# Will this change to a Trainium2 kernel pass its check?

The kernel runs 3 model parts in a row (gpt2xl, stablelm, starcoder3) on the 8 cores of one Trainium2 chip. It is written with Tile and Bass and kept as a source tree under src/, which a build step joins into one file. The check builds it, runs it in the instruction-level simulator with the race detector on, and compares the outputs with a reference. The source before the change passes.

## The change

~~~diff
--- a/src/common/exchange.py
+++ b/src/common/exchange.py
@@ -15,19 +15,21 @@
         sem = self.slot()
         inc = sum(self.cc.remote_dma_broadcast_einops(out, src, remote_sem=sem, sizes=sizes, **{kind: pattern}) for out, src in sends)
         self.cc.wait_inc(sem, inc, acquire=[out for out, _ in sends])
-    def to_rank0(self, out, src):
+    def to_rank0(self, out, *parts):
         cc, sem, m = self.cc, self.slot(), self.m
         peers = [get_cc_xor_peer_info(rank, rank) for rank in range(1, 8)]
         for arm in m.tc.SwitchCoreId([mybir.EngineType.Pool], n=256):
             rank = arm.logical % 8
             if rank:
                 peer = get_cc_xor_peer_info(arm.logical, rank, node_id_4=arm.node_id_4)
-                cc.remote_dma(out[rank], src, remote_sem=sem, pid=peer.peer_pid, routing_id=peer.peer_routing_id,
-                              dma_engine_mask=peer.peer_dma_mask)
+                for at, src in parts:
+                    cc.remote_dma(out[rank, at:at + src.shape[0]], src, remote_sem=sem, pid=peer.peer_pid,
+                                  routing_id=peer.peer_routing_id, dma_engine_mask=peer.peer_dma_mask)
             else:
                 cc.wait_entry_barrier(synchronizes=[out])
-                cc.wait_inc(sem, sum(p.peer_dma_mask.bit_count() for p in peers), acquire=[out[1:8]])
-        m.nc.sync.dma_start(out[0], src)
+                cc.wait_inc(sem, len(parts) * sum(p.peer_dma_mask.bit_count() for p in peers), acquire=[out[1:8]])
+        for at, src in parts:
+            m.nc.sync.dma_start(out[0, at:at + src.shape[0]], src)
 def opened(m, outs, sems):
     return m.tc.collective(replica_groups=CHIP, sems=sems, shared_outs=outs)
 
--- a/src/gpt2xl/config.py
+++ b/src/gpt2xl/config.py
@@ -6,11 +6,13 @@
 FF = 800
 FT = 7
 CHUNKS = [(n * 400, 400) for n in range(4)]
-OCHUNKS = [(0, 448), (448, 448), (896, 448), (1344, 256)]
-ROWS = 96
+ROWS = 112
+HALVES = (slice(0, 48), slice(64, 112))
 CUT = 7
 def place(b):
-    return (b - 2) % 6
+    return (b + 3) % 6
+def row(b):
+    return 16 * place(b) + 16 * (place(b) // 3)
 def krows(k):
     return min(128, D - 128 * k)
 def frows(f):
--- a/src/gpt2xl/exchanges.py
+++ b/src/gpt2xl/exchanges.py
@@ -1,20 +1,16 @@
 from src.gpt2xl import config as c
 def scatter_mix(m, x, half):
-    for blocks in ((0, 2), (2, 3)) if not half else ((0, 3),):
-        lo = 16 * c.place(3 * half + blocks[0])
-        hi = lo + 16 * (blocks[1] - blocks[0])
-        x.scatter("R (S a) i f -> S (i a) R f", (m.mixown[lo:hi, :, :], m.mix[half][:, blocks[0]:blocks[1], :]))
-def gather_h2(m, x):
-    for dst, src in zip(m.h2T, (m.h2own[:, 1, 0:c.CUT], m.h2own[:, 1, c.CUT:], m.h2own[:, 0])):
+    x.scatter("R (S a) i f -> S (i a) R f", (m.mixown[c.HALVES[1 - half]], m.mix[half]))
+def gather_h2(m, x, half):
+    own = m.h2own[half]
+    for dst, src in ((m.h2T[0], own[:, 0:c.CUT]), (m.h2T[1], own[:, c.CUT:])) if half else ((m.h2T[2], own),):
         x.gather("R p f -> S p R f", (dst.rearrange("p r k t -> p r (k t)"), src.rearrange("p k t -> p (k t)")))
 def scatter_part(m, x, b):
     x.scatter("R (S a) n -> S (R a) n", (m.recv[b], m.part[b % 2]))
-ROWS = ((64, (0, 1)), (0, (2, 3, 4, 5)))
 def send_y0(m, x, n):
-    lo, blocks = ROWS[n]
-    x.to_rank0(m.y0all[n], m.y0[lo:lo + 16 * len(blocks), :])
+    x.to_rank0(m.y0all[n], *(((0, m.y0[96:112, :]), (16, m.y0[0:48, :])) if n else ((0, m.y0[64:96, :]),)))
 def store_y0(m, n):
-    for i, b in enumerate(ROWS[n][1]):
+    for i, b in enumerate(((0, 1), (2, 3, 4, 5))[n]):
         m.nc.sync.dma_start(m.outs[0][128 * b:128 * b + 128, :].rearrange("(r a) n -> r a n", r=8), m.y0all[n][:, 16 * i:16 * i + 16, :],
                             cond=m.pid == 0, max_dma_last_dim=1600)
 
--- a/src/gpt2xl/finish.py
+++ b/src/gpt2xl/finish.py
@@ -4,7 +4,7 @@
 from src.gpt2xl import config as c
 ALU = mybir.AluOpType
 def run(m, s, blocks, banks, chunks, after=None):
-    lo, n = 16 * c.place(blocks[0]), 16 * len(blocks)
+    lo, n = c.row(blocks[0]), 16 * len(blocks)
     for i in range(0, len(chunks), 2):
         pair, use = chunks[i:i + 2], [banks[(i + g) % len(banks)] for g in range(2)]
         chains = [[(rows_of(m, 16 * j, n), m.recv[b][:, a:a + size]) for j, b in enumerate(blocks)] for a, size in pair]
--- a/src/gpt2xl/front.py
+++ b/src/gpt2xl/front.py
@@ -1,5 +1,6 @@
 from src.common import consts, warm
 from src.common.lines import section
+from src.gpt2xl import config as c
 from src.gpt2xl import head24, loads, norm1, pads, qkv, vectors
 ORDER = ("S0 S1 C0 S2 T0 C1 S3 T1 V0 C2 S4 T2 v0 V1 C3 S5 T3 v1 V2 C4 A0 v2 T4 C5 S6 A1 T5 C6 A2 T6 "
          "V3 v3 L V4 v4 B0 l V5 v5 B1 B2").split()
@@ -40,7 +41,7 @@
                     loads.out(m, s, centred[4], centred[5])
                     loads.mlp(m, s)
             elif step == "T6":
-                turned[b] = head24.turn(m, s, centred[b], m.xhat[0][0:96, :], m.bank[0:2], g_a)
+                turned[b] = head24.turn(m, s, centred[b], m.xhat[0][0:c.ROWS, :], m.bank[0:2], g_a)
             elif step[0] == "T":
                 turned[b], xhat_free[b] = norm1.turn(m, s, b, centred[b], g_a)
                 if b == 0:
--- a/src/gpt2xl/head24.py
+++ b/src/gpt2xl/head24.py
@@ -7,12 +7,13 @@
 ACT = mybir.ActivationFunctionType
 ALU = mybir.AluOpType
 AX = mybir.AxisListType
+N = c.ROWS
 def turn(m, s, mark, xhat, banks, cols):
     gains, biases = columns(m, 0, 13)
     ps = flip.transposes(m, s, xhat, [(128 * k, c.krows(k)) for k in range(c.KT)], banks, 8, mark)
     return flip.scaled(m, s, ps, lambda k: m.hTown[0:c.krows(k), k, :], gains, biases, cols, first=m.act)
 def project(m, s, bank, bias, *ready):
-    ps = bank.f32[0:96, 0:192]
+    ps = bank.f32[0:N, 0:192]
     mark = gemm.chain(m, s, ps, bank, [(m.hTown[:, k, :], m.w24[:, k, :]) for k in range(c.KT)], *ready)
     m.dve.wait(mark, bias)
     mark = m.dve.tick(m.nc.vector.tensor_tensor(m.qkv24, ps, m.b24, ALU.add))
@@ -20,25 +21,27 @@
     s.last(m.dve, m.qkv24, m.b24, bank.f32)
     return mark
 def split(m, s, bank, ready):
-    ps = bank.bf16[0:64, 0:192]
+    ps = bank.bf16[0:64, 0:2 * N]
     m.pe.wait(ready, *bank.freed)
     for i in range(2):
-        inst = m.nc.tensor.transpose(ps[:, 96 * i:96 * i + 96], m.qkv24[:, 64 * i:64 * i + 64], m.ident[0:96, 0:96])
+        inst = m.nc.tensor.transpose(ps[:, N * i:N * i + N], m.qkv24[:, 64 * i:64 * i + 64], m.ident[0:N, 0:N])
     mark = m.pe.tick(inst)
     s.last(m.pe, m.qkv24, m.ident, bank.f32)
-    flip.copied(m, s, m.act, m.kT24, ps[:, 96:192], mark, bank)
-    flip.copied(m, s, m.act, m.qT24[0:64, :], ps[:, 0:96], mark, bank)
+    flip.copied(m, s, m.act, m.kT24, ps[:, N:2 * N], mark, bank)
+    flip.copied(m, s, m.act, m.qT24[0:64, :], ps[:, 0:N], mark, bank)
 def gather(m, x):
     x.gather("R p t -> S p R t", (m.K24[0:64, :, :], m.kT24))
     x.gather("R p e -> S p R e", (m.V24[:, :, 0:64], m.qkv24[:, 128:192]))
 def load_tables(m, s):
-    own = np.array([128 * ((p + 2) % 6) + a for p in range(6) for a in range(16)], np.float32)
+    own = np.full(N, 1e6, np.float32)
+    for b in range(c.BLOCKS):
+        own[c.row(b):c.row(b) + 16] = 128 * b + np.arange(16)
     core = 16 * np.arange(8, dtype=np.float32)
     data = ((core[:, None] + own[None, :]).reshape(-1), (own[None, :] - core[:, None]).reshape(-1), own, core)
     keys, queries, rows, index = (m.nc.inline_tensor(t, name) for t, name in zip(data, ("t_keys", "t_queries", "t_rows", "t_core")))
-    marks = [m.stream.load(s, dst, [(dst, t[0:768][None, :].partition_broadcast(96))]) for dst, t in zip(m.tables, (keys, queries))]
-    marks.append(m.stream.load(s, m.bounds[0], [(m.bounds[0], rows[0:96][:, None])]))
-    marks.append(m.stream.load(s, m.bounds[1], [(m.bounds[1], index[bass.ds(m.pid, 1)][None, :].partition_broadcast(96))]))
+    marks = [m.stream.load(s, dst, [(dst, t[0:8 * N][None, :].partition_broadcast(N))]) for dst, t in zip(m.tables, (keys, queries))]
+    marks.append(m.stream.load(s, m.bounds[0], [(m.bounds[0], rows[0:N][:, None])]))
+    marks.append(m.stream.load(s, m.bounds[1], [(m.bounds[1], index[bass.ds(m.pid, 1)][None, :].partition_broadcast(N))]))
     return marks
 def masks(m, s, ready):
     g = m.nc.gpsimd
@@ -50,19 +53,19 @@
         m.pool.tick(g.tensor_scalar(m.masks24[i], m.tables[i], m.bounds[2 + i], NEVER, beyond, ALU.mult))
     s.last(m.pool, *m.bounds, *m.tables, *m.masks24)
 def attend(m, s, banks):
-    nc, one = m.nc, m.ident[0:96, 0:96]
+    nc, one, wide = m.nc, m.ident[0:N, 0:N], 4 * N
     marks = []
     for n in range(2):
-        ps = banks[n].f32[0:96, 0:384]
+        ps = banks[n].f32[0:N, 0:wide]
         m.pe.wait(*banks[n].freed)
         nc.tensor.matmul(ps, m.qT24, m.K24[:, 4 * n:4 * n + 4, :], start=True, stop=False)
-        m.dve.wait(m.pe.tick(nc.tensor.matmul(ps, one, m.masks24[0][:, 384 * n:384 * n + 384], start=False, stop=True)))
+        m.dve.wait(m.pe.tick(nc.tensor.matmul(ps, one, m.masks24[0][:, wide * n:wide * n + wide], start=False, stop=True)))
         marks.append(m.dve.tick(nc.vector.tensor_reduce(m.mx24[:, n:n + 1], ps, AX.X, ALU.max)))
         banks[n].freed = (marks[-1],)
     m.dve.wait(marks[-1])
     mark = m.dve.tick(nc.vector.tensor_reduce(m.negm24, m.mx24, AX.X, ALU.max, negate=True))
     s.last(m.dve, m.mx24, m.negm24, banks[0].f32, banks[1].f32)
-    row = banks[4].bf16[0:1, 512:608]
+    row = banks[4].bf16[0:1, 512:512 + N]
     m.pe.wait(mark, *banks[4].freed)
     m.act.wait(m.pe.tick(nc.tensor.transpose(row, m.negm24, one)))
     row = m.act.tick(nc.scalar.copy(m.qT24[64:65, :], row))
@@ -72,14 +75,14 @@
         bank = banks[2 + n]
         m.pe.wait(*bank.freed)
         for r in range(4):
-            nc.tensor.matmul(bank.f32[0:96, 96 * r:96 * r + 96], m.K24[:, 4 * n + r, :], m.qT24, start=not r, stop=False, skip_group_check=True)
-        mask = m.masks24[1][:, 384 * n:384 * n + 384]
-        m.act.wait(m.pe.tick(nc.tensor.matmul(bank.f32[0:96, 0:384], one, mask, start=False, stop=True, skip_group_check=True)))
+            nc.tensor.matmul(bank.f32[0:N, N * r:N * r + N], m.K24[:, 4 * n + r, :], m.qT24, start=not r, stop=False, skip_group_check=True)
+        mask = m.masks24[1][:, wide * n:wide * n + wide]
+        m.act.wait(m.pe.tick(nc.tensor.matmul(bank.f32[0:N, 0:wide], one, mask, start=False, stop=True, skip_group_check=True)))
         out = m.P24[:, 4 * n:4 * n + 4, :].rearrange("p r t -> p (r t)")
-        exps.append(m.act.tick(nc.scalar.activation(out, bank.f32[0:96, 0:384], ACT.Exp, scale=0.125)))
+        exps.append(m.act.tick(nc.scalar.activation(out, bank.f32[0:N, 0:wide], ACT.Exp, scale=0.125)))
         bank.freed = (exps[-1],)
     s.last(m.act, m.qT24, m.P24, *(b.f32 for b in banks[2:5]))
-    ps = banks[4].f32[0:96, 0:65]
+    ps = banks[4].f32[0:N, 0:65]
     m.pe.wait(*exps)
     for r in range(8):
         inst = nc.tensor.matmul(ps, m.P24[:, r, :], m.V24[:, r, :], start=r == 0, stop=r == 7)
--- a/src/gpt2xl/loads.py
+++ b/src/gpt2xl/loads.py
@@ -15,9 +15,10 @@
     return columns(m, s, m.wv, [(0, "w_v", 0, 192)])
 def head24(m, s):
     w = columns(m, s, m.w24, [(64 * i, name, 1536, 64) for i, name in enumerate(("w_q", "w_k", "w_v"))])
-    parts = [(m.xown[16 * c.place(b):16 * c.place(b) + 16, :], m.ins["gpt2xl_x"][bass.ds(m.pid * 16 + 128 * b, 16), :]) for b in range(c.BLOCKS)]
+    todo = [(c.row(b), b) for b in range(c.BLOCKS)] + [(48, 0)]
+    parts = [(m.xown[to:to + 16, :], m.ins["gpt2xl_x"][bass.ds(m.pid * 16 + 128 * b, 16), :]) for to, b in todo]
     x = m.stream.load(s, m.xown, parts)
-    parts = [(m.b24[:, 64 * i:64 * i + 64], m.ins["gpt2xl_" + name][1536:1600][None, :].partition_broadcast(96))
+    parts = [(m.b24[:, 64 * i:64 * i + 64], m.ins["gpt2xl_" + name][1536:1600][None, :].partition_broadcast(c.ROWS))
              for i, name in enumerate(("b_q", "b_k", "b_v"))]
     return w, x, m.stream.load(s, m.b24, parts)
 def out(m, s, *after):
@@ -28,7 +29,7 @@
     m.stream.load(s, m.wdn, tiled(m.wdn, w[0:768, :]))
     m.stream.load(s, m.wdn6, [(m.wdn6[32 * n:32 * n + 32, :], w[768:800, 400 * n:400 * n + 400]) for n in range(4)])
 def bias_out(m, s):
-    m.stream.load(s, m.rowb, [(m.rowb, m.ins["gpt2xl_b_o"][None, :].partition_broadcast(96))])
+    m.stream.load(s, m.rowb, [(m.rowb, m.ins["gpt2xl_b_o"][None, :].partition_broadcast(c.ROWS))])
 def bias_down(m, s):
-    m.stream.load(s, m.rowd, [(m.rowd, m.ins["gpt2xl_b_down"][None, :].partition_broadcast(96))])
+    m.stream.load(s, m.rowd, [(m.rowd, m.ins["gpt2xl_b_down"][None, :].partition_broadcast(c.ROWS))])
 
--- a/src/gpt2xl/norm2.py
+++ b/src/gpt2xl/norm2.py
@@ -4,19 +4,21 @@
 from src.gpt2xl.norm1 import columns
 ALU = mybir.AluOpType
 CUT = 900
-def run(m, s, stats_mark, banks):
-    st, mv = m.st[0][0:c.ROWS, :, :], m.mv[0][0:c.ROWS, :]
-    mark = norm.aggregate(m, s, st, mv, 4, stats_mark)
-    root, mark = norm.scales(m, s, mv, c.EPS, mark)
-    ready = [norm.centred(m, s, line, m.xhat2[:, a:b], m.xres[:, a:b], mv, one)
-             for line, a, b, one in ((m.dve, 0, CUT, root), (m.act, CUT, c.D, mark))]
-    m.pool.wait(mark)
-    pad = m.pool.tick(m.nc.gpsimd.memset(m.h2own[64:128, :, 12, :], 0.0))
-    s.last(m.pool, m.h2own)
+def pad(m, s):
+    m.pool.settle()
+    for t in m.h2own:
+        mark = m.pool.tick(m.nc.gpsimd.memset(t[64:128, 12, :], 0.0))
+    s.last(m.pool, *m.h2own)
+    return mark
+def centre(m, s, half, mark):
+    rows = c.HALVES[half]
+    st, mv, out, x = (t[rows] for t in (m.st[half], m.mv[half], m.xhat2, m.xres))
+    root, mark = norm.scales(m, s, mv, c.EPS, norm.aggregate(m, s, st, mv, 4, mark))
+    return [norm.centred(m, s, line, out[:, a:b], x[:, a:b], mv, one) for line, a, b, one in ((m.dve, 0, CUT, root), (m.act, CUT, c.D, mark))]
+def turn(m, s, half, banks, *ready):
     gains, biases = columns(m, 30, 43)
-    ps = flip.transposes(m, s, m.xhat2, [(128 * k, c.krows(k)) for k in range(c.KT)], banks, 9, *ready)
-    ps = [(t.rearrange("p (h t) -> p h t", h=2), mark, bank) for t, mark, bank in ps]
-    flip.scaled(m, s, ps, lambda k: m.h2own[0:c.krows(k), :, k, :], gains, biases, pad)
+    ps = flip.transposes(m, s, m.xhat2[c.HALVES[half]], [(128 * k, c.krows(k)) for k in range(c.KT)], banks, 7, *ready)
+    flip.scaled(m, s, ps, lambda k: m.h2own[half][0:c.krows(k), k, :], gains, biases)
 def with_bias(m, s):
     m.pool.settle()
     mark = m.pool.tick(m.nc.gpsimd.tensor_tensor(m.xres, m.xres, m.rowd, ALU.add))
--- a/src/gpt2xl/plan.py
+++ b/src/gpt2xl/plan.py
@@ -1,4 +1,4 @@
-from src.common.arena import F32
+from src.common.arena import BF16, F32
 from src.gpt2xl import config as c
 def place(m):
     p = m.arena.place
@@ -13,24 +13,24 @@
     m.xhat = [p(f"centred{i}", "F", 3072 + 3200 * i, [128, c.D]) for i in range(3)]
     m.PT = [p(f"PT{i}", "F", 7680 + 4608 * i, [128, 6, c.HALF]) for i in range(2)]
     m.mix = [p(f"mix{h}", "F", 16896 + 1536 * h, [128, 3, 192]) for h in range(2)]
-    m.mixown = p("mixown", "F", 0, [96, 8, 192])
-    m.mixT = p("mixT", "F", 4096, [128, c.KT, 96])
-    m.xhat2 = p("xhat2", "F", 7680, [96, c.D])
-    m.h2own = p("h2own", "F", 10880, [128, 2, c.KT, 48])
+    m.mixown = p("mixown", "F", 0, [c.ROWS, 8, 192])
+    m.mixT = [p(f"mixT{h}", "F", 4096 + 1248 * h, [128, c.KT, 48]) for h in range(2)]
+    m.xhat2 = p("xhat2", "F", 7680, [c.ROWS, c.D])
+    m.h2own = [p(f"h2own{h}", "F", 10880 + 1248 * h, [128, c.KT, 48]) for h in range(2)]
     m.part = [p(f"part{i}", "F", 4736 + 3200 * i, [128, c.D]) for i in range(2)]
     m.QT = [p(f"QT{h}", "G", 2304 * h, [128, c.SLOTS, c.HALF]) for h in range(2)]
     m.KTr = [p(f"KTr{h}", "G", 4608 + 2304 * h, [128, c.SLOTS, c.HALF]) for h in range(2)]
     m.V = p("V", "G", 9216, [128, c.BLOCKS, c.SLOTS, 65])
     m.hid = [p(f"hid{h}", "G", 5376 * h, [128, 6, c.HALF]) for h in range(2)]
     m.hid6 = [p(f"hid6{h}", "G", 5376 * h + 4608, [128, c.HALF]) for h in range(2)]
-    m.y0 = p("y0own", "G", 10752, [96, c.D])
-    m.xres = p("xres", "H", 0, [96, c.D], F32)
+    m.y0 = p("y0own", "G", 10752, [c.ROWS, c.D])
+    m.xres = p("xres", "H", 0, [c.ROWS, c.D], F32)
     m.wo = p("wo", "A", 0, [128, c.KT, c.D])
     m.wup = p("wup", "B", 0, [128, c.KT, c.FF])
     m.wdn = p("wdn", "B", 21504, [128, 6, c.D])
     m.wdn6 = p("wdn6", "B", 40704, [128, 400])
     m.wup6 = p("wup6", "F", 13408, [128, c.KT, 128])
-    m.rowd = p("rowd", "G", 10752, [96, c.D])
+    m.rowd = p("rowd", "G", 10752, [c.ROWS, c.D])
     m.stage1 = p("stage1", "H", 0, [26, 128])
     m.stage1b = p("stage1b", "H", 256, [3, 128])
     m.stage1c = p("stage1c", "H", 512, [33, 128])
@@ -42,21 +42,23 @@
     m.bv = p("bv", "K", 2528, [128, 192])
     last_head(m, p)
 def last_head(m, p):
-    m.xown = p("xown", "C", 0, [96, c.D])
-    m.rowb = p("rowb", "C", 3200, [96, c.D])
-    m.hTown = p("hTown", "C", 6400, [128, c.KT, 96])
-    m.b24 = p("b24", "C", 8896, [96, 192])
-    m.qkv24 = p("qkv24", "C", 9280, [96, 192])
-    m.kT24 = p("kT24", "C", 9664, [64, 96])
-    m.tables = [p(f"table{i}", "C", 9856 + 3072 * i, [96, 768], F32) for i in range(2)]
-    m.bounds = [p(f"bound{i}", "C", 16000 + 32 * i, [96, 1], F32) for i in range(4)]
-    m.masks24 = [p(f"mask24{i}", "C", 16128 + 1536 * i, [96, 768]) for i in range(2)]
-    m.K24 = p("K24", "C", 19200, [128, 8, 96])
-    m.V24 = p("V24", "C", 20736, [96, 8, 65])
-    m.qT24 = p("qT24", "C", 21792, [128, 96])
-    m.P24 = p("P24", "C", 21984, [96, 8, 96])
-    m.negm24 = p("negm24", "C", 23520, [96, 1])
-    m.mx24 = p("mx24", "C", 23552, [96, 2], F32)
-    m.rinv24 = p("rinv24", "C", 23584, [96, 1], F32)
-    m.mix24 = p("mix24", "C", 23616, [96, 64])
+    n, at = c.ROWS, 0
+    for name, shape, dtype in (
+            ("xown", [n, c.D], BF16), ("rowb", [n, c.D], BF16),
+            ("hTown", [128, c.KT, n], BF16), ("b24", [n, 192], BF16), ("qkv24", [n, 192], BF16), ("kT24", [64, n], BF16),
+            ("table0", [n, 8 * n], F32), ("table1", [n, 8 * n], F32), *((f"bound{i}", [n, 1], F32) for i in range(4)),
+            ("mask240", [n, 8 * n], BF16), ("mask241", [n, 8 * n], BF16),
+            ("mix24", [n, 64], BF16),
+            ("K24", [128, 8, n], BF16),
+            ("V24", [n, 8, 65], BF16), ("qT24", [128, n], BF16), ("P24", [n, 8, n], BF16),
+            ("negm24", [n, 1], BF16), ("mx24", [n, 2], F32), ("rinv24", [n, 1], F32)):
+        if name == "mix24":
+            at = max(at, 20480)
+        size = 4 if dtype == F32 else 2
+        for d in shape[1:]:
+            size *= d
+        setattr(m, name, p(name, "C", at, shape, dtype))
+        at += (size + 31) // 32 * 32
+    m.tables, m.masks24 = [m.table0, m.table1], [m.mask240, m.mask241]
+    m.bounds = [m.bound0, m.bound1, m.bound2, m.bound3]
 
--- a/src/gpt2xl/project.py
+++ b/src/gpt2xl/project.py
@@ -6,31 +6,30 @@
     m.pool.settle()
     m.pool.tick(m.nc.gpsimd.tensor_tensor(m.xres, m.xown, m.rowb, ALU.add))
     s.last(m.pool, m.xres, m.xown, m.rowb)
-def turned(m, s, banks):
-    nc, n = m.nc, c.ROWS
-    pad = m.dve.tick(nc.vector.memset(m.mixT[64:128, 12, :], 0.0))
-    s.last(m.dve, m.mixT)
-    flat = m.mixown.rearrange("p r f -> p (r f)")
+def turned(m, s, half, banks):
+    nc, rows, out, n = m.nc, c.HALVES[half], m.mixT[half], 48
+    pad = m.dve.tick(nc.vector.memset(out[64:128, 12, :], 0.0))
+    s.last(m.dve, out)
+    flat = m.mixown[rows].rearrange("p r f -> p (r f)")
     ps = flip.transposes(m, s, flat, [(128 * k, 128) for k in range(12)], banks, 8)
     last = banks[1].bf16[0:64, 4 * n:5 * n]
-    mark = m.pe.tick(nc.tensor.transpose(last, m.mix24, m.ident[0:n, 0:n]))
+    mark = m.pe.tick(nc.tensor.transpose(last, m.mix24[rows], m.ident[rows, rows]))
     s.last(m.pe, m.mix24, banks[1].f32)
-    a = flip.copied(m, s, m.dve, m.mixT[:, 0:8, :], banks[0].bf16[:, 0:8 * n].rearrange("p (k t) -> p k t", t=n), ps[0][1], banks[0])
-    b = flip.copied(m, s, m.act, m.mixT[:, 8:12, :], banks[1].bf16[:, 0:4 * n].rearrange("p (k t) -> p k t", t=n), mark, banks[1])
-    b = flip.copied(m, s, m.act, m.mixT[0:64, 12, :], last, mark, banks[1])
+    a = flip.copied(m, s, m.dve, out[:, 0:8, :], banks[0].bf16[:, 0:8 * n].rearrange("p (k t) -> p k t", t=n), ps[0][1], banks[0])
+    b = flip.copied(m, s, m.act, out[:, 8:12, :], banks[1].bf16[:, 0:4 * n].rearrange("p (k t) -> p k t", t=n), mark, banks[1])
+    b = flip.copied(m, s, m.act, out[0:64, 12, :], last, mark, banks[1])
     return a, b, pad
-def multiply(m, s, ready, banks):
-    nc = m.nc
-    for n, (a, size) in enumerate(c.OCHUNKS):
-        bank = banks[n]
-        ps = bank.f32[0:c.ROWS, 0:size]
-        pairs = [(m.mixT[:, k, :], m.wo[:, k, a:a + size]) for k in range(c.KT)]
-        m.dve.wait(gemm.chain(m, s, ps, bank, pairs, *ready))
-        mark = m.dve.tick(nc.vector.tensor_tensor(m.xres[:, a:a + size], ps, m.xres[:, a:a + size], ALU.add))
-        bank.freed = (mark,)
-        s.last(m.dve, bank.f32)
+def multiply(m, s, half, n, banks, *ready):
+    rows, pair = c.HALVES[half], c.CHUNKS[2 * n:2 * n + 2]
+    chains = [[(m.mixT[half][:, k, :], m.wo[:, k, a:a + size]) for k in range(c.KT)] for a, size in pair]
+    outs, read = gemm.beside(m, s, 48, 400, banks, chains, *ready)
+    m.dve.wait(read)
+    for g, (a, size) in enumerate(pair):
+        x = m.xres[rows, a:a + size]
+        mark = m.dve.tick(m.nc.vector.tensor_tensor(x, outs[g], x, ALU.add))
+        banks[g].freed = (mark,)
         m.dve.wait(mark)
-        mark = m.dve.tick(nc.vector.bn_stats(m.st[0][0:c.ROWS, n, :], m.xres[:, a:a + size]))
-    s.last(m.dve, m.xres, m.st[0])
+        mark = m.dve.tick(m.nc.vector.bn_stats(m.st[half][rows, 2 * n + g, :], x))
+    s.last(m.dve, m.xres, m.st[half], *(b.f32 for b in banks))
     return mark
 
--- a/src/schedule.py
+++ b/src/schedule.py
@@ -24,7 +24,7 @@
     front.start(m)
     vectors.first(m)
     consts.make(m)
-    scratch = m.mixT.rearrange("p k t -> p (k t)")
+    scratch = m.mixT[0].rearrange("p k t -> p (k t)")
     consts.pick(m, scratch[:, 0:128].rearrange("p (r a) -> p r a", r=8))
     constants3.pick8(m, scratch[:, 128:192].rearrange("p (r a) -> p r a", r=8))
     constants3.make(m)
@@ -44,21 +44,32 @@
     with section(m, "head24") as s:
         head24.attend(m, s, m.bank[0:5])
 def gpt2xl_middle(m, x):
-    with section(m, "project") as s:
-        mixT = project.turned(m, s, m.bank[0:2])
+    with section(m, "project1") as s:
+        pad = norm2.pad(m, s)
+        one = project.turned(m, s, 1, m.bank[0:2])
         keys3.load(m, s, m.Kn, "k_past", m.pe.mark())
-        hidden2.gate_weights(m, s)
         pads.repeated(m, s)
-        mark = project.multiply(m, s, mixT, m.bank[2:6])
-        norm2.run(m, s, mark, m.bank[6:8] + m.bank[0:2])
-    exchanges.gather_h2(m, x)
-    with section(m, "keys") as s:
+        project.multiply(m, s, 1, 0, m.bank[2:4], *one)
+        zero = project.turned(m, s, 0, m.bank[6:8])
+        mark = project.multiply(m, s, 1, 1, m.bank[4:6])
+        ready = norm2.centre(m, s, 1, mark)
+        project.multiply(m, s, 0, 0, m.bank[0:2], *zero)
+        mark = project.multiply(m, s, 0, 1, m.bank[2:4])
+        norm2.turn(m, s, 1, m.bank[6:8], *ready, pad)
+    exchanges.gather_h2(m, x, 1)
+    with section(m, "project0") as s:
+        ready = norm2.centre(m, s, 0, mark)
+        keys3.turn(m, s, m.bank[0:4], range(7))
+        norm2.turn(m, s, 0, m.bank[6:8], *ready)
+        keys3.turn(m, s, m.bank[0:4], range(7, 9))
         norm2.with_bias(m, s)
-        keys3.turn(m, s, m.bank[2:6])
+    exchanges.gather_h2(m, x, 0)
 def gpt2xl_up(m):
     def loads_of_the_next(mark):
-        weights(m, s, [(m.wd2, "stablelm_w_down")], mark)
+        m.sp.wait(mark)
+        hidden2.gate_weights(m, s)
         hidden2.up_weights(m, s)
+        weights(m, s, [(m.wd2, "stablelm_w_down")])
         down2.load_selectors(m, s)
     with section(m, "up1") as s:
         up.run(m, s, 1, m.bank[0:4], ((0, 1, 2, 3), (4, 5, 6)), loads_of_the_next)
@@ -85,7 +96,7 @@
     exchanges.send_y0(m, x, 0)
 def ahead(m, x):
     low, high = m.bank[0:4], m.bank[4:8]
-    block(m, x, 5, high)
+    block(m, x, 2, high)
     with section(m, "ahead") as s:
         ready = ahead2.hidden(m, s, m.bank[0:3], lambda mark: project3.load(m, s, mark))
         first = ahead2.down(m, s, 0, (m.bank[3], m.bank[4]), ready)
@@ -95,9 +106,9 @@
     with section(m, "ahead_b") as s:
         second(s)
     enter3.gather_parts(m, x, 1)
-    block(m, x, 2, low, lambda s: (enter3.selectors(m, s), down2.select(m, s, m.hid2, slice(64, 192))))
-    block(m, x, 3, high)
-    block(m, x, 4, low)
+    block(m, x, 3, low, lambda s: (enter3.selectors(m, s), down2.select(m, s, m.hid2, slice(64, 192))))
+    block(m, x, 4, high)
+    block(m, x, 5, low)
     m.todo.add(hidden2.units(m, m.bank[5:8]) + down2.units(m, (m.bank[7], m.bank[5], m.bank[6])))
 def starcoder3_enter(m, x):
     with section(m, "rows3") as s:
@@ -115,7 +126,8 @@
     project3.scatter(m, x)
     down2.scatter_a(m, x)
     with section(m, "finish_b") as s:
-        finish.run(m, s, (2, 3, 4, 5), m.bank[0:4], c1.CHUNKS)
+        finish.run(m, s, (3, 4, 5), m.bank[0:4], c1.CHUNKS)
+        finish.run(m, s, (2,), m.bank[0:4], c1.CHUNKS)
         m.todo.fill(s)
     exchanges.send_y0(m, x, 1)
     with section(m, "backlog") as s:
@@ -169,7 +181,7 @@
         consts.turned(m, s, m.stage1c, m.cols1, 30, 33, m.bank[6])
         consts.turned(m, s, m.stage2, m.cols2, 0, 32, m.bank[7])
         constants3.gains(m, s, m.bank[5])
-    phase(m, 5, [m.mixown, m.K24, m.V24], gpt2xl_attention)
+    phase(m, 4, [m.mixown, m.K24, m.V24], gpt2xl_attention)
     phase(m, 3, m.h2T, gpt2xl_middle)
     gpt2xl_up(m)
     phase(m, 5, [*m.recv[0:2], m.h1A, m.h1B, m.y0all[0]], gpt2xl_down)
--- a/src/stablelm/down.py
+++ b/src/stablelm/down.py
@@ -49,7 +49,7 @@
              for g in range(4)]
     bank.freed = tuple(marks)
 def send(m, x):
-    x.to_rank0(m.y1all, m.y1)
+    x.to_rank0(m.y1all, (0, m.y1))
 def store(m):
     for to, n, src in ((0, 8, m.y1all[:, 0:8, :]), (64, 16, m.y1all[4:8, 8:24, :]), (128, 16, m.y1all[0:4, 8:24, :])):
         m.nc.sync.dma_start(m.outs[1][to:to + 64, :].rearrange("(r a) n -> r a n", a=n), src, cond=m.pid == 0, max_dma_last_dim=2048)
--- a/src/starcoder3/keys.py
+++ b/src/starcoder3/keys.py
@@ -4,9 +4,10 @@
     src = m.ins["starcoder3_" + name].rearrange("t g (p j) e -> p g t (j e)", j=c.NJ)
     parts = [(dst[:, 3 * g:3 * g + 3, :, :].rearrange("p t j e -> p t (j e)"), src[:, g, :, :]) for g in range(2)]
     return m.stream.load(s, dst, parts, *after)
-def turn(m, s, banks):
+def turn(m, s, banks, portions=range(9), *ready):
     flat, out = (t.rearrange("p a j e -> p (a j) e") for t in (m.Kn, m.KT3))
-    for n in range(9):
+    m.pe.wait(*ready)
+    for n in portions:
         bank, w = banks[n % len(banks)], min(8, 66 - 8 * n)
         m.pe.wait(*bank.freed)
         for i in range(w):
~~~

## Review

The diff makes norm2.centre call norm.scales and norm.aggregate once and norm.centred twice per half, on row slices, and drops the m.pool.wait(mark) of norm2.run. Where are these functions, flip.transposes, gemm.beside and the line methods wait, settle and tick defined, and who else calls the norm functions?

~~~text
$ grep -rnE 'def (scales|aggregate|centred|transposes|scaled|copied|beside|chain|wait|settle|tick|last|place|scatter|gather|load|columns|rows_of|phase|section)\(|norm\.(scales|aggregate|centred)|beside\(' src
src/starcoder3/output.py:14:def gather(m, x):
src/starcoder3/values.py:25:def gather(m, x):
src/starcoder3/project.py:3:def load(m, s, *after):
src/starcoder3/project.py:22:def scatter(m, x):
src/starcoder3/plan.py:3:def place(m):
src/starcoder3/enter.py:49:    root, _ = norm.scales(m, s, m.mv3, c.EPS, mark, bias=False)
src/starcoder3/enter.py:50:    return norm.centred(m, s, m.dve, m.xhat3, m.x3, m.mv3, root)
src/starcoder3/rotary.py:17:    beside()
src/starcoder3/keys.py:3:def load(m, s, dst, name, *after):
src/schedule.py:159:def phase(m, sems, outs, *stages):
src/common/flip.py:4:def transposes(m, s, src, tiles, banks, split, *ready):
src/common/flip.py:21:def scaled(m, s, flipped, dst, gains, biases, *free, first=None, handed=0):
src/common/flip.py:41:def copied(m, s, line, dst, ps, mark, bank, *free):
src/common/norm.py:10:def aggregate(m, s, st, mv, n, mark, again=0):
src/common/norm.py:18:def scales(m, s, mv, eps, mark, bias=True):
src/common/norm.py:30:def centred(m, s, line, out, src, mv, *ready):
src/common/arena.py:28:    def place(self, name, zone, at, shape, dtype=BF16):
src/common/gemm.py:2:def chain(m, s, out, bank, pairs, *ready, later=None):
src/common/gemm.py:28:def beside(m, s, rows, cols, banks, chains, *ready, later=None):
src/common/lines.py:6:    def tick(self, inst):
src/common/lines.py:10:    def wait(self, *marks):
src/common/lines.py:18:    def settle(self):
src/common/lines.py:23:    def last(self, line, *tensors):
src/common/lines.py:35:def section(m, name):
src/common/stream.py:8:    def load(self, s, dst, parts, *after, reads=(), by=None):
src/common/tables.py:3:def place(m):
src/common/consts.py:21:def columns(m, stage, cols, n, bank):
src/common/consts.py:40:def rows_of(m, first, n):
src/common/exchange.py:10:    def gather(self, pattern, *sends, **sizes):
src/common/exchange.py:12:    def scatter(self, pattern, *sends, **sizes):
src/build.py:158:def load(name):
src/build.py:181:    def place(name):
src/gpt2xl/norm1.py:8:    return norm.scales(m, s, mv, c.EPS, norm.stats(m, s, x, c.CHUNKS, st, mv, (loaded, mv_free)), bias=False)[0]
src/gpt2xl/norm1.py:11:    return norm.centred(m, s, m.dve, xhat, x, mv, scaled, xhat_free)
src/gpt2xl/norm1.py:12:def columns(m, gain, bias):
src/gpt2xl/config.py:12:def place(b):
src/gpt2xl/norm2.py:9:    mark = norm.aggregate(m, s, st, mv, 4, stats_mark)
src/gpt2xl/norm2.py:10:    root, mark = norm.scales(m, s, mv, c.EPS, mark)
src/gpt2xl/norm2.py:11:    ready = [norm.centred(m, s, line, m.xhat2[:, a:b], m.xres[:, a:b], mv, one)
src/gpt2xl/head24.py:31:def gather(m, x):
(50 lines in all)
~~~

The grep put aggregate, scales and centred at src/common/norm.py lines 10, 18 and 30, called from norm2.py lines 9 to 11. On which lines do the writers and readers of the scales run, and which waits does each function make before it reads?

~~~text
$ cat -n src/common/norm.py | sed -n '1,45p'
1	from concourse import mybir
2	ALU = mybir.AluOpType
3	ACT = mybir.ActivationFunctionType
4	def stats(m, s, src, chunks, st, mv, ready, again=0):
5	    nc, n = m.nc, len(chunks)
6	    m.dve.wait(*ready)
7	    for i, (a, size) in enumerate(chunks):
8	        mark = m.dve.tick(nc.vector.bn_stats(st[:, i, :], src[:, a:a + size]))
9	    return aggregate(m, s, st, mv, n, mark, again)
10	def aggregate(m, s, st, mv, n, mark, again=0):
11	    nc = m.nc
12	    m.dve.wait(mark)
13	    if again:
14	        m.dve.wait(m.dve.tick(nc.vector.tensor_copy(st[:, n:n + again, :], st[:, 0:again, :])))
15	    mark = m.dve.tick(nc.vector.bn_aggr(mv[:, 0:2], st[:, 0:n + again, :]))
16	    s.last(m.dve, st, mv)
17	    return mark
18	def scales(m, s, mv, eps, mark, bias=True):
19	    g, lo, n = m.nc.gpsimd, mv.start_partition(), mv.shape[0]
20	    m.dve.wait(mark)
21	    m.pool.wait(m.dve.tick(m.nc.vector.tensor_scalar(mv[:, 1:2], mv[:, 1:2], eps, None, ALU.add)))
22	    m.pool.settle()
23	    root = m.pool.tick(g.tensor_tensor(mv[:, 2:3], mv[:, 1:2], m.minus_half[lo:lo + n, :], ALU.pow))
24	    s.last(m.dve, mv)
25	    if bias:
26	        m.pool.wait(root)
27	        mark = m.pool.tick(g.tensor_scalar(mv[:, 3:4], mv[:, 0:1], mv[:, 2:3], -1.0, ALU.mult, ALU.mult))
28	    s.last(m.pool, mv, m.minus_half)
29	    return root, mark
30	def centred(m, s, line, out, src, mv, *ready):
31	    line.wait(*ready)
32	    if line is m.act:
33	        inst = m.nc.scalar.activation(out, src, ACT.Identity, bias=mv[:, 3:4], scale=mv[:, 2:3])
34	    else:
35	        inst = m.nc.vector.tensor_scalar(out, src, mv[:, 0:1], mv[:, 2:3], ALU.subtract, ALU.mult)
36	    mark = line.tick(inst)
37	    s.last(line, out, src, mv)
38	    return mark
~~~

In norm.py lines 10 to 38 aggregate runs on DVE, scales on DVE and then on Pool, and centred waits on the marks it is given, here the root or the bias mark. s.last is called at lines 16 to 37. How do wait, settle, last and section in src/common/lines.py treat marks and closing accesses?

~~~text
$ cat -n src/common/lines.py | sed -n '1,70p'
1	from contextlib import contextmanager
2	class Line:
3	    def __init__(self, m, name, engine, step=1):
4	        self.name, self.e, self.sem, self.step = name, engine, m.tc.alloc_semaphore("line_" + name), step
5	        self.n, self.seen, self.part = 0, {}, None
6	    def tick(self, inst):
7	        inst.then_inc(self.sem, self.step)
8	        self.n += self.step
9	        return self, self.n, self.part
10	    def wait(self, *marks):
11	        for mark in marks:
12	            if mark is None or mark[2] != self.part or self.seen.get(mark[0].name, 0) >= mark[1]:
13	                continue
14	            self.seen[mark[0].name] = mark[1]
15	            self.e.wait_ge(mark[0].sem, mark[1])
16	    def mark(self):
17	        return self, self.n, self.part
18	    def settle(self):
19	        self.wait(self.mark())
20	class Section:
21	    def __init__(self, m, serial):
22	        self.m, self.ends, self.serial = m, {}, serial
23	    def last(self, line, *tensors):
24	        for t in tensors:
25	            name = t.tensor.name
26	            self.ends.setdefault(name, [self.m.arena.whole[name], {}])[1][line.name] = (line, line.n)
27	    def fill(self, done):
28	        for t, by in self.ends.values():
29	            for line, n in by.values():
30	                done.setdefault((line.sem, n), []).append(t)
31	        for line in self.m.lines:
32	            if line.n:
33	                done.setdefault((line.sem, line.n), [])
34	@contextmanager
35	def section(m, name):
36	    done, s = {}, Section(m, m.sections)
37	    m.sections += 1
38	    for line in m.lines:
39	        line.n, line.seen, line.part = 0, {}, s.serial
40	    with m.tc.tile_critical(name=name, done=done):
41	        yield s
42	        s.fill(done)
43	def make(m):
44	    nc = m.nc
45	    m.sections = 0
46	    m.pe, m.act, m.dve, m.pool, m.sp = (
47	        Line(m, n, e) for n, e in (("pe", nc.tensor), ("act", nc.scalar), ("dve", nc.vector), ("pool", nc.gpsimd), ("sp", nc.sync)))
48	    m.lines = [m.pe, m.act, m.dve, m.pool, m.sp]
~~~

lines.py lines 10 to 19 make settle wait on the line's own count and skip marks of another section. The diff puts with_bias, a Pool write of xres, into centre's section project0. In src/starcoder3/keys.py, do the portions 7 and 8 ahead of it make Pool wait on PE work?

~~~text
$ cat -n src/starcoder3/keys.py | sed -n '1,30p'
1	from src.common import flip
2	from src.starcoder3 import config as c
3	def load(m, s, dst, name, *after):
4	    src = m.ins["starcoder3_" + name].rearrange("t g (p j) e -> p g t (j e)", j=c.NJ)
5	    parts = [(dst[:, 3 * g:3 * g + 3, :, :].rearrange("p t j e -> p t (j e)"), src[:, g, :, :]) for g in range(2)]
6	    return m.stream.load(s, dst, parts, *after)
7	def turn(m, s, banks):
8	    flat, out = (t.rearrange("p a j e -> p (a j) e") for t in (m.Kn, m.KT3))
9	    for n in range(9):
10	        bank, w = banks[n % len(banks)], min(8, 66 - 8 * n)
11	        m.pe.wait(*bank.freed)
12	        for i in range(w):
13	            inst = m.nc.tensor.transpose(bank.bf16[:, 128 * i:128 * i + 128], flat[:, 8 * n + i, :], m.ident)
14	        mark = m.pe.tick(inst)
15	        s.last(m.pe, bank.f32, m.Kn, m.ident)
16	        dst = out[:, 8 * n:8 * n + w, :].rearrange("p a e -> p (a e)")
17	        flip.copied(m, s, (m.dve, m.act)[n % 2], dst, bank.bf16[:, 0:128 * w], mark, bank)
~~~

The grep put transposes, scaled and copied at src/common/flip.py lines 4, 21 and 41; the diff's norm2.turn calls the first two, ahead of the Pool write of xres. On which engines does scaled run its products, and does Pool there wait on a PE mark that follows centred?

~~~text
$ cat -n src/common/flip.py | sed -n '1,55p'
1	from concourse import mybir
2	ALU = mybir.AluOpType
3	ACT = mybir.ActivationFunctionType
4	def transposes(m, s, src, tiles, banks, split, *ready):
5	    n, lo, out = src.shape[0], src.start_partition(), []
6	    m.pe.wait(*ready)
7	    for i, (a, r) in enumerate(tiles):
8	        bank, at = (banks[0], i) if i < split else (banks[1], i - split)
9	        if not at:
10	            m.pe.wait(*bank.freed)
11	        ps = bank.bf16[0:r, at * n:(at + 1) * n]
12	        inst = m.nc.tensor.transpose(ps, src[:, a:a + r], m.ident[lo:lo + n, lo:lo + n])
13	        out.append([ps, None, bank])
14	        if i + 1 in (split, len(tiles)):
15	            mark = m.pe.tick(inst)
16	            s.last(m.pe, bank.f32)
17	            for o in out:
18	                o[1] = o[1] or mark
19	    s.last(m.pe, src, m.ident)
20	    return out
21	def scaled(m, s, flipped, dst, gains, biases, *free, first=None, handed=0):
22	    first = first or m.dve
23	    other = m.act if first is m.dve else m.dve
24	    split = next(k for k, (_, _, bank) in enumerate(flipped) if bank is not flipped[0][2])
25	    end = len(flipped) - handed
26	    marks = {}
27	    for line, tiles in ((other, range(split, end)), (first, range(split)), (first, range(end, len(flipped)))):
28	        for k in tiles:
29	            ps, mark, bank = flipped[k]
30	            r, out = ps.shape[0], dst(k)
31	            line.wait(mark, *free, *(bank.freed if k == end else ()))
32	            if line is m.dve:
33	                inst = m.nc.vector.tensor_scalar(out, ps, gains(k, r), biases(k, r), ALU.mult, ALU.add)
34	            else:
35	                inst = m.nc.scalar.activation(out, ps, ACT.Identity, bias=biases(k, r), scale=gains(k, r))
36	        if tiles:
37	            marks[line.name] = line.tick(inst)
38	            bank.freed = (*(bank.freed if tiles[0] == end else ()), marks[line.name])
39	            s.last(line, bank.f32, out, gains(k, r), biases(k, r))
40	    return tuple(marks.values())
41	def copied(m, s, line, dst, ps, mark, bank, *free):
42	    line.wait(mark, *free)
43	    mark = line.tick(m.nc.vector.tensor_copy(dst, ps) if line is m.dve else m.nc.scalar.copy(dst, ps))
44	    bank.freed = (mark,)
45	    s.last(line, dst, bank.f32)
46	    return mark
~~~

keys.py line 17 copies on DVE or ACT, and flip.py lines 27 to 37 scale on ACT and DVE; neither file's printed lines hold a Pool wait. That leaves with_bias, from the diff's norm2.py. Does its full body in src/gpt2xl/norm2.py wait for the DVE and ACT reads of xres by centred?

~~~text
$ cat -n src/gpt2xl/norm2.py | sed -n '1,30p'
1	from concourse import mybir
2	from src.common import flip, norm
3	from src.gpt2xl import config as c
4	from src.gpt2xl.norm1 import columns
5	ALU = mybir.AluOpType
6	CUT = 900
7	def run(m, s, stats_mark, banks):
8	    st, mv = m.st[0][0:c.ROWS, :, :], m.mv[0][0:c.ROWS, :]
9	    mark = norm.aggregate(m, s, st, mv, 4, stats_mark)
10	    root, mark = norm.scales(m, s, mv, c.EPS, mark)
11	    ready = [norm.centred(m, s, line, m.xhat2[:, a:b], m.xres[:, a:b], mv, one)
12	             for line, a, b, one in ((m.dve, 0, CUT, root), (m.act, CUT, c.D, mark))]
13	    m.pool.wait(mark)
14	    pad = m.pool.tick(m.nc.gpsimd.memset(m.h2own[64:128, :, 12, :], 0.0))
15	    s.last(m.pool, m.h2own)
16	    gains, biases = columns(m, 30, 43)
17	    ps = flip.transposes(m, s, m.xhat2, [(128 * k, c.krows(k)) for k in range(c.KT)], banks, 9, *ready)
18	    ps = [(t.rearrange("p (h t) -> p h t", h=2), mark, bank) for t, mark, bank in ps]
19	    flip.scaled(m, s, ps, lambda k: m.h2own[0:c.krows(k), :, k, :], gains, biases, pad)
20	def with_bias(m, s):
21	    m.pool.settle()
22	    mark = m.pool.tick(m.nc.gpsimd.tensor_tensor(m.xres, m.xres, m.rowd, ALU.add))
23	    s.last(m.pool, m.xres, m.rowd)
24	    return mark
~~~

norm2.py lines 20 to 24 hold one settle, and no wait on DVE or ACT, before the Pool write of xres. Next hazard from the diff: keys3.load of Kn runs while mix24 and mixown half 0 still wait, the gate weights move into loads_of_the_next, and the tiles in zone C grow. Where do Kn and the tiles in zones A, C and F lie?

~~~text
$ grep -rnE 'p\(f?"[A-Za-z0-9{}_]+", "[ACFH]"|"Kn"|"KT3"|"wg|ZONES|zones? ?=|def gate_weights|"minus_half|"(st|mv)[{0-9]' src
src/starcoder3/plan.py:5:    m.KT3 = p("KT3", "A", 24576, [128, c.PAIRS, c.NJ, 128])
src/starcoder3/plan.py:6:    m.Kn = p("Kn", "E", 0, [128, c.PAIRS, c.NJ, 128])
src/starcoder3/plan.py:15:    m.stage3 = p("stage3", "H", 1024, [12, 512])
src/starcoder3/plan.py:27:    m.st3 = p("st3", "K", 1952, [128, 6], F32)
src/starcoder3/plan.py:28:    m.mv3 = p("mv3", "K", 2272, [128, 4], F32)
src/starcoder3/plan.py:32:    m.q72 = p("q72", "F", 16768, [72, 128], F32)
src/starcoder3/plan.py:33:    m.kn = p("kn", "F", 17280, [3, 256], F32)
src/starcoder3/plan.py:34:    m.vn = p("vn", "F", 18304, [3, 256], F32)
src/starcoder3/plan.py:51:    m.y3low = p("y3low", "H", 3712, [24, 384], F32)
src/starcoder3/plan.py:52:    m.y3 = p("y3", "C", 4096, [24, 384])
src/starcoder3/plan.py:55:    m.mixc = p("mixc", "C", 6400, [128, 24, 24])
src/common/tables.py:12:    m.minus_half = p("minus_half", "K", 1792, [128, 1], F32)
src/common/tables.py:15:    m.stage2 = p("stage2", "H", 768, [32, 128])
src/gpt2xl/plan.py:12:    m.xt = [p(f"xt{b}", "A", 3200 * b, [128, c.D]) for b in range(c.BLOCKS)]
src/gpt2xl/plan.py:13:    m.xhat = [p(f"centred{i}", "F", 3072 + 3200 * i, [128, c.D]) for i in range(3)]
src/gpt2xl/plan.py:14:    m.PT = [p(f"PT{i}", "F", 7680 + 4608 * i, [128, 6, c.HALF]) for i in range(2)]
src/gpt2xl/plan.py:15:    m.mix = [p(f"mix{h}", "F", 16896 + 1536 * h, [128, 3, 192]) for h in range(2)]
src/gpt2xl/plan.py:16:    m.mixown = p("mixown", "F", 0, [96, 8, 192])
src/gpt2xl/plan.py:17:    m.mixT = p("mixT", "F", 4096, [128, c.KT, 96])
src/gpt2xl/plan.py:18:    m.xhat2 = p("xhat2", "F", 7680, [96, c.D])
src/gpt2xl/plan.py:19:    m.h2own = p("h2own", "F", 10880, [128, 2, c.KT, 48])
src/gpt2xl/plan.py:20:    m.part = [p(f"part{i}", "F", 4736 + 3200 * i, [128, c.D]) for i in range(2)]
src/gpt2xl/plan.py:27:    m.xres = p("xres", "H", 0, [96, c.D], F32)
src/gpt2xl/plan.py:28:    m.wo = p("wo", "A", 0, [128, c.KT, c.D])
src/gpt2xl/plan.py:32:    m.wup6 = p("wup6", "F", 13408, [128, c.KT, 128])
src/gpt2xl/plan.py:34:    m.stage1 = p("stage1", "H", 0, [26, 128])
src/gpt2xl/plan.py:35:    m.stage1b = p("stage1b", "H", 256, [3, 128])
src/gpt2xl/plan.py:36:    m.stage1c = p("stage1c", "H", 512, [33, 128])
src/gpt2xl/plan.py:37:    m.st = [p(f"st{i}", "K", at, [128, 4, 6], F32) for i, at in enumerate((2304, 2112))]
src/gpt2xl/plan.py:38:    m.mv = [p(f"mv{i}", "K", at, [128, 4], F32) for i, at in enumerate((2400, 2208))]
src/gpt2xl/plan.py:45:    m.xown = p("xown", "C", 0, [96, c.D])
src/gpt2xl/plan.py:46:    m.rowb = p("rowb", "C", 3200, [96, c.D])
src/gpt2xl/plan.py:47:    m.hTown = p("hTown", "C", 6400, [128, c.KT, 96])
src/gpt2xl/plan.py:48:    m.b24 = p("b24", "C", 8896, [96, 192])
src/gpt2xl/plan.py:49:    m.qkv24 = p("qkv24", "C", 9280, [96, 192])
src/gpt2xl/plan.py:50:    m.kT24 = p("kT24", "C", 9664, [64, 96])
src/gpt2xl/plan.py:51:    m.tables = [p(f"table{i}", "C", 9856 + 3072 * i, [96, 768], F32) for i in range(2)]
src/gpt2xl/plan.py:52:    m.bounds = [p(f"bound{i}", "C", 16000 + 32 * i, [96, 1], F32) for i in range(4)]
src/gpt2xl/plan.py:53:    m.masks24 = [p(f"mask24{i}", "C", 16128 + 1536 * i, [96, 768]) for i in range(2)]
src/gpt2xl/plan.py:54:    m.K24 = p("K24", "C", 19200, [128, 8, 96])
(59 lines in all)
~~~

Kn lies in zone E at 0 and KT3 in A at 24576, over wo at A 0 that project1 reads before project0 writes KT3; mix24 and mixown lie in C and F. Zone C must take the diff's tiles up to rinv24. What are the zone sizes in src/common/arena.py, and how does place bound and part its tiles?

~~~text
$ cat -n src/common/arena.py | sed -n '1,60p'
1	from concourse import mybir
2	BF16, F32 = mybir.dt.bfloat16, mybir.dt.float32
3	P = 128
4	SLAB = 212_800
5	ZONE = dict(
6	    A=0,
7	    B=41_600,
8	    C=84_800,
9	    D=129_856,
10	    E=149_824,
11	    F=166_720,
12	    G=186_688,
13	    H=202_112,
14	    K=208_512,
15	)
16	class Bank:
17	    def __init__(self, nc, n):
18	        self.f32 = nc.alloc_psum_tensor(f"bank{n}", [P, 512], F32)[:]
19	        self.bf16 = self.f32.bitcast(BF16)
20	        self.freed = ()
21	class Arena:
22	    def __init__(self, nc):
23	        self.nc = nc
24	        self.base = (nc.sbuf_base + 31) // 32 * 32
25	        self.slab = nc.alloc_sbuf_tensor("slab", [P, SLAB], mybir.dt.uint8)
26	        self.bank = [Bank(nc, n) for n in range(8)]
27	        self.whole = {b.f32.tensor.name: b.f32 for b in self.bank}
28	    def place(self, name, zone, at, shape, dtype=BF16):
29	        size = 4 if dtype == F32 else 2
30	        for n in shape[1:]:
31	            size *= n
32	        start = ZONE[zone] + at
33	        assert start % 32 == 0 and start + size <= SLAB, (name, start, size)
34	        t = self.nc.alloc_sbuf_tensor_at(name, list(shape), dtype, offset=self.base + start)[:]
35	        self.whole[t.tensor.name] = t
36	        return t
~~~

arena.py gives C 45056 bytes, from 84800 to 129856, and the diff's C tiles end near 26272, so they fit, and Kn starts E at 149824. Which further tiles lie in C, D and E, and does any in D or E overlap mix24?

~~~text
$ grep -rnE '"[CDE]", |def gate_weights|def up_weights|stream\.load\(.*(wg|gate|wu2|wd2)|def turned|m\.h2T =|m\.wg2? =' src
src/starcoder3/plan.py:6:    m.Kn = p("Kn", "E", 0, [128, c.PAIRS, c.NJ, 128])
src/starcoder3/plan.py:9:    m.w3s = p("w3s", "E", 13312, [128, 2, c.KT, 32])
src/starcoder3/plan.py:10:    m.b3w = p("b3w", "E", 13312, [24, 448])
src/starcoder3/plan.py:11:    m.p16 = p("p16", "D", 12800, [128, c.DIN])
src/starcoder3/plan.py:12:    m.p8 = p("p8", "D", 16896, [128, c.DIN // 2])
src/starcoder3/plan.py:22:    m.x3 = p("x3", "D", 12800, [128, 512])
src/starcoder3/plan.py:23:    m.xhat3 = p("xhat3", "D", 13824, [128, 512])
src/starcoder3/plan.py:24:    m.gained3 = p("gained3", "D", 14848, [128, c.KT, 24], F32)
src/starcoder3/plan.py:25:    m.h3T = p("h3T", "D", 17152, [128, c.KT, 24])
src/starcoder3/plan.py:26:    m.spread = [p("spread0", "G", 13952, [128, 2, 128], F32), p("spread1", "D", 18944, [128, 2, 128], F32)]
src/starcoder3/plan.py:30:    m.q3low = p("q3low", "E", 14336, [24, 448], F32)
src/starcoder3/plan.py:36:    m.turn = [p(f"turn{i}", "D", 13824 + 512 * i, [72, 128], F32) for i in range(2)]
src/starcoder3/plan.py:37:    m.turn += [p(f"turn{i}", "D", 12800 + i * 1024, [3, 256], F32) for i in (2, 3)]
src/starcoder3/plan.py:38:    m.qr = p("qr", "D", 16896, [72, 128])
src/starcoder3/plan.py:39:    m.kr = p("kr", "D", 17152, [3, 256])
src/starcoder3/plan.py:40:    m.vnb = p("vnb", "D", 17664, [3, 256])
src/starcoder3/plan.py:41:    m.kT3 = p("kT3", "D", 18176, [128, 2, 3])
src/starcoder3/plan.py:42:    m.qT3 = p("qT3", "D", 18208, [128, 72])
src/starcoder3/plan.py:43:    m.mx3 = [p(f"mx3{i}", "D", 18368 + 160 * i, [128, 72]) for i in range(3)]
src/starcoder3/plan.py:44:    m.P3 = p("P3", "D", 0, [128, c.NJ, c.NS])
src/starcoder3/plan.py:45:    m.pnew = p("pnew", "D", 1600, [3, 72])
src/starcoder3/plan.py:46:    m.mixT3 = p("mixT3", "D", 1760, [128, 72])
src/starcoder3/plan.py:47:    m.rs = p("rs", "D", 1920, [128, 72], F32)
src/starcoder3/plan.py:48:    m.snb = p("snb", "D", 2208, [3, 72])
src/starcoder3/plan.py:49:    m.diag = p("diag", "D", 2368, [72, 72])
src/starcoder3/plan.py:50:    m.neg72 = p("neg72", "D", 2528, [72, 1], F32)
src/starcoder3/plan.py:52:    m.y3 = p("y3", "C", 4096, [24, 384])
src/starcoder3/plan.py:55:    m.mixc = p("mixc", "C", 6400, [128, 24, 24])
src/starcoder3/rotary.py:3:def turned(m, s, line, out, src, n, tmps, *ready):
src/common/consts.py:25:def turned(m, s, stage, cols, at, n, bank, *ready):
src/gpt2xl/project.py:9:def turned(m, s, banks):
src/gpt2xl/plan.py:5:    m.hT = [p(f"hT{h}", "D", h * 9984, [128, c.KT, c.HALF]) for h in range(2)]
src/gpt2xl/plan.py:7:    m.h2T = [p(f"h2T{i}", "D", at, [128, 8, n, 48]) for i, (at, n) in enumerate(tiles)]
src/gpt2xl/plan.py:8:    m.recv = [p(f"recv{b}", "D", at, [128, c.D]) for b, at in enumerate((9984, 13184, 0, 3200, 6400, 9600))]
src/gpt2xl/plan.py:9:    m.wqk = p("wqk", "E", 0, [128, c.KT, 384])
src/gpt2xl/plan.py:10:    m.wv = p("wv", "E", 9984, [128, c.KT, 192])
src/gpt2xl/plan.py:11:    m.w24 = p("w24", "E", 14976, [128, c.KT, 192])
src/gpt2xl/plan.py:45:    m.xown = p("xown", "C", 0, [96, c.D])
src/gpt2xl/plan.py:46:    m.rowb = p("rowb", "C", 3200, [96, c.D])
src/gpt2xl/plan.py:47:    m.hTown = p("hTown", "C", 6400, [128, c.KT, 96])
(67 lines in all)
~~~

The grep shows no tile in D or E overlapping mix24 in C, and recv[2] and recv[5] at D 0 and 9600. The diff moves block 5 in ahead from first to last, behind blocks 2, 3 and 4, and moves with_bias in gpt2xl_middle. In src/schedule.py, what separated with_bias from centred before, and in which phase are those blocks sent?

~~~text
$ cat -n src/schedule.py | sed -n '44,122p'
44	    with section(m, "head24") as s:
45	        head24.attend(m, s, m.bank[0:5])
46	def gpt2xl_middle(m, x):
47	    with section(m, "project") as s:
48	        mixT = project.turned(m, s, m.bank[0:2])
49	        keys3.load(m, s, m.Kn, "k_past", m.pe.mark())
50	        hidden2.gate_weights(m, s)
51	        pads.repeated(m, s)
52	        mark = project.multiply(m, s, mixT, m.bank[2:6])
53	        norm2.run(m, s, mark, m.bank[6:8] + m.bank[0:2])
54	    exchanges.gather_h2(m, x)
55	    with section(m, "keys") as s:
56	        norm2.with_bias(m, s)
57	        keys3.turn(m, s, m.bank[2:6])
58	def gpt2xl_up(m):
59	    def loads_of_the_next(mark):
60	        weights(m, s, [(m.wd2, "stablelm_w_down")], mark)
61	        hidden2.up_weights(m, s)
62	        down2.load_selectors(m, s)
63	    with section(m, "up1") as s:
64	        up.run(m, s, 1, m.bank[0:4], ((0, 1, 2, 3), (4, 5, 6)), loads_of_the_next)
65	def block(m, x, b, banks, before=None):
66	    with section(m, f"down{b}") as s:
67	        if before:
68	            before(s)
69	        down.run(m, s, b, banks)
70	    exchanges.scatter_part(m, x, b)
71	def gpt2xl_down(m, x):
72	    low, high = m.bank[0:4], m.bank[4:8]
73	    block(m, x, 0, high)
74	    block(m, x, 1, low)
75	    with section(m, "up0") as s:
76	        up.run(m, s, 0, high, [(f,) for f in range(3)])
77	        mark = finish.run(m, s, (0, 1), low, c2.STATS, enter2.statistics(m, s))
78	        centred = enter2.centre(m, s, mark)
79	        down2.residual(m, s, centred[0])
80	        down2.select(m, s, m.hidA, slice(0, 64))
81	        up.run(m, s, 0, high, [(f,) for f in range(3, 6)])
82	        enter2.turn(m, s, centred, low[0])
83	        up.run(m, s, 0, high, [(6,)])
84	    enter2.gather(m, x)
85	    exchanges.send_y0(m, x, 0)
86	def ahead(m, x):
87	    low, high = m.bank[0:4], m.bank[4:8]
88	    block(m, x, 5, high)
89	    with section(m, "ahead") as s:
90	        ready = ahead2.hidden(m, s, m.bank[0:3], lambda mark: project3.load(m, s, mark))
91	        first = ahead2.down(m, s, 0, (m.bank[3], m.bank[4]), ready)
92	        second = ahead2.down(m, s, 1, (m.bank[5], m.bank[6]), ready)
93	        first(s)
94	    enter3.gather_parts(m, x, 0)
95	    with section(m, "ahead_b") as s:
96	        second(s)
97	    enter3.gather_parts(m, x, 1)
98	    block(m, x, 2, low, lambda s: (enter3.selectors(m, s), down2.select(m, s, m.hid2, slice(64, 192))))
99	    block(m, x, 3, high)
100	    block(m, x, 4, low)
101	    m.todo.add(hidden2.units(m, m.bank[5:8]) + down2.units(m, (m.bank[7], m.bank[5], m.bank[6])))
102	def starcoder3_enter(m, x):
103	    with section(m, "rows3") as s:
104	        keys3.load(m, s, m.V3, "v_past")
105	        mark = enter3.sums(m, s, m.bank[4])
106	        enter3.rows(m, s, mark)
107	        m.todo.fill(s)
108	        mark = enter3.spread(m, s, mark, m.bank[0])
109	        m.todo.fill(s)
110	        mark = enter3.centre(m, s, mark, m.bank[0])
111	        h3 = enter3.turn(m, s, mark, m.bank[1])
112	        m.todo.fill(s)
113	        project3.run(m, s, h3, m.bank[2])
114	        m.todo.flush(s)
115	    project3.scatter(m, x)
116	    down2.scatter_a(m, x)
117	    with section(m, "finish_b") as s:
118	        finish.run(m, s, (2, 3, 4, 5), m.bank[0:4], c1.CHUNKS)
119	        m.todo.fill(s)
120	    exchanges.send_y0(m, x, 1)
121	    with section(m, "backlog") as s:
122	        enter3.own_columns(m, s)
~~~

Lines 47 to 57 show that with_bias stood in another section, keys, ahead of keys3.turn and behind gather_h2, and the reordered blocks go through scatter_part in ahead. The diff also makes project.multiply call gemm.beside with 48 rows. Which partitions do its outs take, and does its second result carry a mark that orders the DVE add?

~~~text
$ cat -n src/common/gemm.py | sed -n '1,60p'
1	from concourse import mybir
2	def chain(m, s, out, bank, pairs, *ready, later=None):
3	    m.pe.wait(*ready, *bank.freed)
4	    n = len(pairs)
5	    for k, (lhsT, rhs, *at) in enumerate(pairs):
6	        m.pe.wait(*(later or {}).get(k, ()))
7	        to = out[:, at[0]:at[0] + rhs.shape[-1]] if at else out
8	        inst = m.nc.tensor.matmul(to, lhsT, rhs, start=k == 0, stop=k == n - 1)
9	    mark = m.pe.tick(inst)
10	    _listed(m, s, [bank], pairs)
11	    return mark
12	def _listed(m, s, banks, pairs):
13	    seen = set()
14	    for t in (*(bank.f32 for bank in banks), *(t for pair in pairs for t in pair[:2])):
15	        if t.tensor.name not in seen:
16	            seen.add(t.tensor.name)
17	            s.last(m.pe, t)
18	def twins(m, s, rows, cols, bank, pairs, *ready, later=None):
19	    parts = [bank.f32[a:a + rows, 0:cols] for a in (0, 64)]
20	    m.pe.wait(*ready, *bank.freed)
21	    n = len(pairs)
22	    for k, (lhsT, rhs) in enumerate(pairs):
23	        m.pe.wait((later or {}).get(k))
24	        inst = m.nc.tensor.matmul(parts[k % 2], lhsT, rhs, start=k < 2, stop=k >= n - 2, tile_position=(0, 64 * (k % 2)))
25	    mark = m.pe.tick(inst)
26	    _listed(m, s, [bank], pairs)
27	    return parts, mark
28	def beside(m, s, rows, cols, banks, chains, *ready, later=None):
29	    outs = [bank.f32[a:a + rows, 0:cols] for bank, a in zip(banks, (0, 64))]
30	    m.pe.wait(*ready, *banks[0].freed, *banks[1].freed)
31	    for k in range(max(map(len, chains))):
32	        m.pe.wait((later or {}).get(k))
33	        for g in range(2):
34	            for lhsT, rhs, *at in chains[g][k:k + 1]:
35	                a = at[0] if at else 0
36	                inst = m.nc.tensor.matmul(outs[g][:, a:a + rhs.shape[-1]], lhsT, rhs, start=k == 0, stop=k == len(chains[g]) - 1,
37	                                          tile_position=(lhsT.start_partition(), 64 * g))
38	    mark = m.pe.tick(inst)
39	    _listed(m, s, banks, [*chains[0], *chains[1]])
40	    return outs, mark
41	def summed(m, s, out, low, high, tmp, mark, bank):
42	    m.act.wait(mark)
43	    a = m.act.tick(m.nc.scalar.copy(tmp, low))
44	    m.dve.wait(a)
45	    d = m.dve.tick(m.nc.vector.tensor_tensor(out, tmp, high, mybir.AluOpType.add))
46	    bank.freed = (a, d)
47	    s.last(m.act, tmp, bank.f32)
48	    s.last(m.dve, out, tmp, bank.f32)
~~~

gemm.py lines 29 to 40 put the second chain at partition 64 and return the PE mark, so that wait holds. The diff cuts attention's phase from 5 to 4, keeps middle's at 3, makes one scatter of the two that scatter_mix had for half 0, and splits gather_h2 by halves. In src/schedule.py, what does phase do with its count, and which later phases hold the recv tiles?

~~~text
$ cat -n src/schedule.py | sed -n '156,200p'
156	    down2.store(m)
157	    output3.gather(m, x)
158	    output3.store(m)
159	def phase(m, sems, outs, *stages):
160	    with exchange.opened(m, outs, sems) as cc:
161	        x = exchange.Phase(m, cc)
162	        for stage in stages:
163	            stage(m, x)
164	        assert x.used == sems, x.used
165	def run(m):
166	    prologue(m)
167	    front.run(m)
168	    with section(m, "vectors") as s:
169	        consts.turned(m, s, m.stage1c, m.cols1, 30, 33, m.bank[6])
170	        consts.turned(m, s, m.stage2, m.cols2, 0, 32, m.bank[7])
171	        constants3.gains(m, s, m.bank[5])
172	    phase(m, 5, [m.mixown, m.K24, m.V24], gpt2xl_attention)
173	    phase(m, 3, m.h2T, gpt2xl_middle)
174	    gpt2xl_up(m)
175	    phase(m, 5, [*m.recv[0:2], m.h1A, m.h1B, m.y0all[0]], gpt2xl_down)
176	    phase(m, 15, [*m.recv[2:6], m.p16, m.p8, m.q72, m.kn, m.vn, m.mixall, m.recvA, m.recvB, m.y0all[1], m.y1all, m.y2],
177	          ahead, lambda m, x: starcoder3_attend(m, x, *starcoder3_enter(m, x)), starcoder3_leave)
~~~

The phase count holds for middle: two gathers for half 1 and one for half 0 meet the assertion on x.used at schedule.py line 164, and recv[2:6] share the phase at line 176. The Pool write of xres in project0 stays without an order after centred. Does the check report that race?

## Verdict

1. The change splits projection and norm2 by row halves. Section project0 now holds centre for half 0, the key transposes, norm2.turn and with_bias.
2. Before, centred ran in section project and with_bias in section keys (schedule.py lines 47 to 57). The xres accesses listed by s.last (norm.py line 37) were handed over at the section's end (lines.py lines 23 to 42).
3. Now both share a section. centred reads xres columns 0 to 900 on DVE and 900 on to the end on ACT (norm.py lines 30 to 38). with_bias writes the whole of xres on Pool after settle alone (norm2.py lines 20 to 24), and settle waits for Pool's own count (lines.py lines 18 and 19).
4. Pool's earlier waits in scales (norm.py lines 21, 22 and 26) come before centred. The steps between use PE, DVE and ACT (keys.py line 17, flip.py lines 27 to 43). PE waits for centred; Pool does not. The write of xres rows 0 to 48 is unordered with both reads.
5. Closed: Kn in E and mix24 in C do not overlap; wo is read in project1 and KT3 written in project0; C's tiles fit; beside returns a PE mark; middle uses three gathers; recv[2:6] share a phase.
6. Open, weighed lower: DMA counts in to_rank0, the new attention count, gate-weight placement, finish at partition 96.
7. The missing wait weighs most: a data race.

Forecast: data race.

## The check

~~~text
tile_stack_gpt2xl_stablelm_starcoder3.py: 46 modules, 1846 lines
E   concourse.bass_interp.WorkerRaceCondition: Worker process crashed during simulation: 1 (exit code 1), 2 (exit code 1), 3 (exit code 1), 7 (exit code 1), 8 (exit code 1)
E   Worker 1 raised bass_rust.RaceCondition: Single-core race (core 0)
E   WRITE(timed_kernel/xres_150) without proper synchronization with prior op READ(timed_kernel/xres_150) which is DVE instruction #176, but this WRITE is only synchronized with DVE instructions through #175.
E   Prior Instruction I-1840 : DVE TensorScalarPtr wait:S[line_pe]>=118 out=[dt.bfloat16@timed_kernel/xhat2_135_set:[[1600, 48], [1, 900]]] in=[dt.float32@timed_kernel/xres_150_set:[[1600, 48], [1, 900]], dt.float32@timed_kernel/mv0_162_set:[[4, 48], [1, 1]], dt.float32@timed_kernel/mv0_162_set+2:[[4, 48], [1, 1]]] op0=AluOpType.subtract reverse0=False op1=AluOpType.mult reverse1=False apply_transpose=False is_tensor_scalar_addr=False is_scalar_tensor_tensor=False is_tensor_tensor_scan=False negate_second_output=False  update:S[line_dve]++1 layer=timed_kernel
E   Current Instruction I-1961 :  PL TensorTensor wait:S[line_pe]>=118 out=[dt.float32@timed_kernel/xres_150_set:[[1600, 112], [1, 1600]]] in=[dt.float32@timed_kernel/xres_150_set:[[1600, 112], [1, 1600]], dt.bfloat16@timed_kernel/rowd_156_set:[[1600, 112], [1, 1600]]] op=AluOpType.add  update:S[line_pool]++1 layer=timed_kernel
E   Prior READ AP: PhysicalAccessPattern(ap=[[1600, 48], [1, 900]], offset=0, dtype=dt.float32, dynamic_ap_info=None, memref='timed_kernel/xres_150', memsetref='timed_kernel/xres_150_set', shape_register=None, bass_ap=None)
E   Current WRITE AP: PhysicalAccessPattern(ap=[[1600, 112], [1, 1600]], offset=0, dtype=dt.float32, dynamic_ap_info=None, memref='timed_kernel/xres_150', memsetref='timed_kernel/xres_150_set', shape_register=None, bass_ap=None)
E   Shadow view of prior READ:1094
E   Shadow view of current WRITE:780
E   Prior Instruction Traceback:
E     File "test_sim_stack_gpt2xl_stablelm_starcoder3.py", line 1161, in test_tile_stack_gpt2xl_stablelm_starcoder3
E       _rtest()
E     File "test_sim_stack_gpt2xl_stablelm_starcoder3.py", line 867, in test_tile_stack_gpt2xl_stablelm_starcoder3
E       _ret = tile_stack_gpt2xl_stablelm_starcoder3_kernel(tc, ins, outs)
E     File "src/main.py:30, in tile_stack_gpt2xl_stablelm_starcoder3_kernel
E       schedule__run(m)
E     File "src/schedule.py:185, in schedule__run
E       schedule__phase(m, 3, m.h2T, schedule__gpt2xl_middle)
E     File "src/schedule.py:175, in schedule__phase
E       stage(m, x)
E     File "src/schedule.py:61, in schedule__gpt2xl_middle
E       ready = gpt2xl_norm2__centre(m, s, 0, mark)
E     File "src/gpt2xl/norm2.py:17, in gpt2xl_norm2__centre
E       return [common_norm__centred(m, s, line, out[:, a:b], x[:, a:b], mv, one) for line, a, b, one in ((m.dve, 0, gpt2xl_norm2__CUT, root), (m.act, gpt2xl_norm2__CUT, gpt2xl_config__D, mark))]
E     File "src/common/norm.py:35, in common_norm__centred
E       inst = m.nc.vector.tensor_scalar(out, src, mv[:, 0:1], mv[:, 2:3], common_norm__ALU.subtract, common_norm__ALU.mult)
E   Current Instruction Traceback:
E     File "test_sim_stack_gpt2xl_stablelm_starcoder3.py", line 1161, in test_tile_stack_gpt2xl_stablelm_starcoder3
E       _rtest()
E     File "test_sim_stack_gpt2xl_stablelm_starcoder3.py", line 867, in test_tile_stack_gpt2xl_stablelm_starcoder3
E       _ret = tile_stack_gpt2xl_stablelm_starcoder3_kernel(tc, ins, outs)
E     File "src/main.py:30, in tile_stack_gpt2xl_stablelm_starcoder3_kernel
E       schedule__run(m)
E     File "src/schedule.py:185, in schedule__run
E       schedule__phase(m, 3, m.h2T, schedule__gpt2xl_middle)
E     File "src/schedule.py:175, in schedule__phase
E       stage(m, x)
E     File "src/schedule.py:65, in schedule__gpt2xl_middle
E       gpt2xl_norm2__with_bias(m, s)
E     File "src/gpt2xl/norm2.py:24, in gpt2xl_norm2__with_bias
E       mark = m.pool.tick(m.nc.gpsimd.tensor_tensor(m.xres, m.xres, m.rowd, gpt2xl_norm2__ALU.add))
E   caused by RuntimeError: in instruction I-1961: OpDebugInfo(OpDebugInfoData { op_name: None, tensorizer_id: None, filename: Some("tile_stack_gpt2xl_stablelm_starcoder3.py"), lineno: Some(866), bass_funcname: Some("gpt2xl_norm2__with_bias"), kernel_name: Some("test_tile_stack_gpt2xl_stablelm_starcoder3:timed_kernel"), 
E   (The other workers' errors are in this exception's `raised`, and on stderr.)
1 failed
~~~

## Finding the cause

The check reports that race: the Pool write of xres, I-1961, is synchronized with DVE through instruction 175 only, and the read by centred is 176. A wait on centred's marks inside with_bias would need the callers. Who calls with_bias and centre, and where do their marks go in the changed source?

~~~text
$ grep -rnE 'with_bias|norm2\.(centre|turn|pad)|ready = norm2|def centre' src
src/starcoder3/enter.py:44:def centre(m, s, mark, bank):
src/schedule.py:48:        pad = norm2.pad(m, s)
src/schedule.py:55:        ready = norm2.centre(m, s, 1, mark)
src/schedule.py:58:        norm2.turn(m, s, 1, m.bank[6:8], *ready, pad)
src/schedule.py:61:        ready = norm2.centre(m, s, 0, mark)
src/schedule.py:63:        norm2.turn(m, s, 0, m.bank[6:8], *ready)
src/schedule.py:65:        norm2.with_bias(m, s)
src/common/norm.py:30:def centred(m, s, line, out, src, mv, *ready):
src/gpt2xl/norm1.py:9:def centre(m, s, b, scaled, xhat_free):
src/gpt2xl/norm2.py:13:def centre(m, s, half, mark):
src/gpt2xl/norm2.py:22:def with_bias(m, s):
src/stablelm/enter.py:13:def centre(m, s, mark):
~~~

The grep lists one caller of with_bias, schedule.py line 65, and the list ready from line 61 is in hand there, made in the same section. Does the changed norm2.py keep those marks whole, with one mark from DVE and one from ACT, and what are its lines in with_bias?

~~~text
$ cat -n src/gpt2xl/norm2.py | sed -n '7,28p'
7	def pad(m, s):
8	    m.pool.settle()
9	    for t in m.h2own:
10	        mark = m.pool.tick(m.nc.gpsimd.memset(t[64:128, 12, :], 0.0))
11	    s.last(m.pool, *m.h2own)
12	    return mark
13	def centre(m, s, half, mark):
14	    rows = c.HALVES[half]
15	    st, mv, out, x = (t[rows] for t in (m.st[half], m.mv[half], m.xhat2, m.xres))
16	    root, mark = norm.scales(m, s, mv, c.EPS, norm.aggregate(m, s, st, mv, 4, mark))
17	    return [norm.centred(m, s, line, out[:, a:b], x[:, a:b], mv, one) for line, a, b, one in ((m.dve, 0, CUT, root), (m.act, CUT, c.D, mark))]
18	def turn(m, s, half, banks, *ready):
19	    gains, biases = columns(m, 30, 43)
20	    ps = flip.transposes(m, s, m.xhat2[c.HALVES[half]], [(128 * k, c.krows(k)) for k in range(c.KT)], banks, 7, *ready)
21	    flip.scaled(m, s, ps, lambda k: m.h2own[half][0:c.krows(k), k, :], gains, biases)
22	def with_bias(m, s):
23	    m.pool.settle()
24	    mark = m.pool.tick(m.nc.gpsimd.tensor_tensor(m.xres, m.xres, m.rowd, ALU.add))
25	    s.last(m.pool, m.xres, m.rowd)
26	    return mark
~~~

The diff puts the calls of schedule.py lines 61 to 65 in section project0. A Pool wait on centred's marks must not hold anything those marks need. Which calls lie between centre at line 61 and with_bias at line 65, and is the name ready overwritten there?

~~~text
$ cat -n src/schedule.py | sed -n '44,68p'
44	    with section(m, "head24") as s:
45	        head24.attend(m, s, m.bank[0:5])
46	def gpt2xl_middle(m, x):
47	    with section(m, "project1") as s:
48	        pad = norm2.pad(m, s)
49	        one = project.turned(m, s, 1, m.bank[0:2])
50	        keys3.load(m, s, m.Kn, "k_past", m.pe.mark())
51	        pads.repeated(m, s)
52	        project.multiply(m, s, 1, 0, m.bank[2:4], *one)
53	        zero = project.turned(m, s, 0, m.bank[6:8])
54	        mark = project.multiply(m, s, 1, 1, m.bank[4:6])
55	        ready = norm2.centre(m, s, 1, mark)
56	        project.multiply(m, s, 0, 0, m.bank[0:2], *zero)
57	        mark = project.multiply(m, s, 0, 1, m.bank[2:4])
58	        norm2.turn(m, s, 1, m.bank[6:8], *ready, pad)
59	    exchanges.gather_h2(m, x, 1)
60	    with section(m, "project0") as s:
61	        ready = norm2.centre(m, s, 0, mark)
62	        keys3.turn(m, s, m.bank[0:4], range(7))
63	        norm2.turn(m, s, 0, m.bank[6:8], *ready)
64	        keys3.turn(m, s, m.bank[0:4], range(7, 9))
65	        norm2.with_bias(m, s)
66	    exchanges.gather_h2(m, x, 0)
67	def gpt2xl_up(m):
68	    def loads_of_the_next(mark):
~~~

schedule.py lines 61 to 65 keep ready unchanged from centre to with_bias, with one DVE and one ACT mark from norm2.py line 17, and both marks carry project0's serial, so wait does not skip them. Does a Pool wait on them ahead of the write of xres remove the race, and does another fault appear behind it?

The message names Pool instruction I-1961, with_bias's write of xres (norm2.py line 24), against DVE instruction I-1840, centred's read of xres at norm.py line 35. Both are in section project0: schedule.py line 61 emits the read and line 65 the write. with_bias settles Pool on its own marks alone, and Pool's last DVE wait, in scales, is one instruction short: synchronized through 175, read at 176. ACT's read of columns 900 to 1600 has no Pool wait either. Before the change with_bias was in section keys, and the end of section project, with xres listed by s.last, ordered the two. The change set it off by moving norm2.with_bias(m, s) into the section that centres half 0, without passing on centre's marks.

~~~diff
--- a/src/gpt2xl/norm2.py
+++ b/src/gpt2xl/norm2.py
@@ -19,8 +19,9 @@
     gains, biases = columns(m, 30, 43)
     ps = flip.transposes(m, s, m.xhat2[c.HALVES[half]], [(128 * k, c.krows(k)) for k in range(c.KT)], banks, 7, *ready)
     flip.scaled(m, s, ps, lambda k: m.h2own[half][0:c.krows(k), k, :], gains, biases)
-def with_bias(m, s):
+def with_bias(m, s, *ready):
     m.pool.settle()
+    m.pool.wait(*ready)
     mark = m.pool.tick(m.nc.gpsimd.tensor_tensor(m.xres, m.xres, m.rowd, ALU.add))
     s.last(m.pool, m.xres, m.rowd)
     return mark
--- a/src/schedule.py
+++ b/src/schedule.py
@@ -62,7 +62,7 @@
         keys3.turn(m, s, m.bank[0:4], range(7))
         norm2.turn(m, s, 0, m.bank[6:8], *ready)
         keys3.turn(m, s, m.bank[0:4], range(7, 9))
-        norm2.with_bias(m, s)
+        norm2.with_bias(m, s, *ready)
     exchanges.gather_h2(m, x, 0)
 def gpt2xl_up(m):
     def loads_of_the_next(mark):
~~~

The race on xres should go, because Pool then waits for the DVE and ACT marks of centred before it writes. The marks need nothing from with_bias, so no cycle of waits arises. The check likely passes; the count in to_rank0 and the place of the gate weights were not opened and remain a smaller risk.

~~~text
tile_stack_gpt2xl_stablelm_starcoder3.py: 46 modules, 1847 lines
Relative error of output 0 in the simulator: 3.959e-03
Relative error of output 1 in the simulator: 5.808e-03
Relative error of output 2 in the simulator: 6.412e-03
1 passed
~~~

The fix was run again with one part left out at a time (lines of the changed kernel):
- src/gpt2xl/norm2.py:22: needed; without it: E   TypeError: gpt2xl_norm2__with_bias() takes 2 positional arguments but 4 were given
- src/gpt2xl/norm2.py:24: needed; without it: E   concourse.bass_interp.WorkerRaceCondition: Worker process crashed during simulation: 3 (exit code 1)
- src/schedule.py:65: needed; without it: E   concourse.bass_interp.WorkerRaceCondition: Worker process crashed during simulation: 3 (exit code 1), 4 (exit code 1), 8 (exit code 1)

## Why

In the changed kernel, section project0 in src/schedule.py holds norm2.centre for half 0 and, behind it, norm2.with_bias. centred in src/common/norm.py reads xres on DVE and ACT; with_bias writes all of xres on Pool after settle, which waits for Pool's own count. The check's RaceCondition names that write, I-1961, as synchronized with DVE through instruction 175 only, while the read I-1840 is 176. Passing centre's two marks to with_bias and waiting on them made the check pass; with the wait left out, a WorkerRaceCondition came back. The runs do not separate the DVE mark from the ACT mark.

Here with_bias's write of xres held in a section after centred's, or in the same section behind centred's marks, and failed in the same section behind settle alone.

Read before the verdict: src/common/norm.py:1-45, src/common/lines.py:1-70, src/starcoder3/keys.py:1-30, src/common/flip.py:1-55, src/gpt2xl/norm2.py:1-30, src/common/arena.py:1-60, src/schedule.py:44-122, src/common/gemm.py:1-60, src/schedule.py:156-200.
